# Will this change to a Trainium2 kernel pass its check?

The kernel runs 3 model parts in a row (whispe, codegen350, persimmon) on the 8 cores of one Trainium2 chip. It is written with Tile and Bass and kept as a source tree under src/, which a build step joins into one file. The check builds it, runs it in the instruction-level simulator with the race detector on, and compares the outputs with a reference. The source before the change passes.

## The change

~~~diff
--- a/src/codegen350/ffn.py
+++ b/src/codegen350/ffn.py
@@ -46,7 +46,7 @@
     if (n, T) == (0, 0):
         K.pe.wait_ge(S.mg, i + 1)
     ffn.down(K, i, n, T, terms(K, b)[1], start=False)
-    sent = [((S.sent_p0, 64), (S.sent_p1, 32))[b]] if n == 0 else []
+    sent = [((S.sent_p0, 64), (S.sent_q1, 32))[b]] if n == 0 else []
     ffn.keep(K, i, n, T, mem.part[:, b, T, 512 * n : 512 * n + 512], sent)
 def deal(K, b, n):
     S, mem, i, half = K.sem, K.mem, ROUND[b], slice(512 * n, 512 * n + 512)
--- a/src/codegen350/loads.py
+++ b/src/codegen350/loads.py
@@ -1,5 +1,5 @@
 from src.common.stream import by_chunk, chunked, gated
-BEHIND = {8: "r_mix0", 10: "r_mix1"}
+BEHIND = {8: ("sent_m0", 1), 11: ("sent_m1", 1)}
 def loads(K):
     m, w = K.mem, lambda n: K.ins["codegen350_" + n]
     wu, wd = by_chunk(w("w_up")), w("w_down").rearrange("(k p) n -> p k n", p=128)
--- a/src/codegen350/order.py
+++ b/src/codegen350/order.py
@@ -15,14 +15,16 @@
     heads(K, 0)
     K.pool.wait_ge(*quadnorm.arrived(K, 4))
     before.deal(K, 2)
-    fuse.chunk(K, 2)
+    for k in (2, 3):
+        fuse.chunk(K, k)
     heads(K, 1)
     before_out.send(K, 0)
     before_out.send(K, 1)
-    fuse.upper(K, 3)
+    for k in (4, 5):
+        fuse.upper(K, k)
     ffn.up(K, 1, 0)
     ffn.gelu(K, 1, 0)
-    for k in (4, 5):
+    for k in (6, 7):
         fuse.upper(K, k)
     K.pe.wait_ge(S.rr, 4)
     K.pe.wait_ge(S.ev, 6)
@@ -34,7 +36,7 @@
     K.act.preload_act_table_set("exp_and_others")
     K.pe.wait_ge(S.ve, 2)
     scores.maxima_row(K, HEADS, 3, 1, on_dve=True)
-    for k in (3, 4, 5):
+    for k in (4, 5, 6, 7):
         fuse.lower(K, k)
     ffn.hidden(K, 1, 0, 0)
     qkv.wait_heads(K)
@@ -60,14 +62,12 @@
     scores.maxima_row(K, HEADS, 4, 0, on_dve=True)
     softmax.piece(K, HEADS, 4, 0, 0)
     softmax.piece(K, HEADS, 4, 0, 1)
-    fuse.chunk(K, 6)
     before_out.add(K, 2)
     K.pool.wait_ge(S.r_p[3][1], exchange.HERE)
     before_out.send(K, 2)
     softmax.values(K, HEADS, 4, 0, 0)
     softmax.values(K, HEADS, 4, 0, 1)
     ffn.mixed(K, 0)
-    fuse.chunk(K, 7)
     ffn.hidden(K, 0, 0, 0)
     ffn.hidden(K, 0, 0, 1)
     out.add(K, 1)
--- a/src/common/exchange.py
+++ b/src/common/exchange.py
@@ -10,10 +10,10 @@
     K.pool.remote_sem_update_broadcast(sem, K.sem.sent)
 def _send(K, dst, src, arrival, sent, **pattern):
     K.pool.remote_dma_broadcast_einops(dst, src, remote_sem=arrival, local_sem=sent, **pattern)
-def gather(K, dst, src, arrival):
-    _send(K, dst, src, arrival, K.sem.sent, repeat="R p f -> S p R f")
-def deal_tokens(K, dst, src, arrival):
-    _send(K, dst, src, arrival, K.sem.sent, rearrange="R (S p) T c -> S (T p) R c")
+def gather(K, dst, src, arrival, sent):
+    _send(K, dst, src, arrival, sent, repeat="R p f -> S p R f")
+def deal_tokens(K, dst, src, arrival, sent):
+    _send(K, dst, src, arrival, sent, rearrange="R (S p) T c -> S (T p) R c")
 def deal_rows(K, dst, src, arrival, sent):
     _send(K, dst, src, arrival, sent, rearrange="R (S p) T f -> S (R p) T f")
 def place_rows(K, dst, src, arrival):
--- a/src/common/quadnorm.py
+++ b/src/common/quadnorm.py
@@ -41,7 +41,7 @@
     K.act.wait_ge(S.tq, q + 1)
     K.act.copy(out=m.hT[:, q, :], in_=out).then_inc(S.hs, 1)
     K.pool.wait_ge(S.hs, q + 1)
-    gather(K, m.every[:, slot], m.hT[:, q, :], S.r_h[q])
+    gather(K, m.every[:, slot], m.hT[:, q, :], S.r_h[q], S.sent_h[q])
 def gathered(K, slot, c):
     j, u = divmod(c, 2)
     at = 32 * (4 * u + j)
--- a/src/common/sems.py
+++ b/src/common/sems.py
@@ -11,7 +11,7 @@
     rq sw t2 r1 rr vt vtt ve
     sq fa fu bc br be bs bu
     f3 y3
-    sent sent_p0 sent_p1 sent_y got0 got0b got1 got20 got21 got22 got23 fin
+    sent sent_m0 sent_m1 sent_h0 sent_h3 sent_h4 sent_h5 sent_p0 sent_p1 sent_q1 sent_y got0 got0b got1 got20 got21 got22 got23 fin
 """.split()
 REMOTE = """
     hello
@@ -30,6 +30,8 @@
             setattr(self, name, tc.alloc_semaphore(name))
         for name in REMOTE:
             setattr(self, name, tc.alloc_semaphore(name, fresh=True))
+        self.sent_m = [self.sent_m0, self.sent_m1, self.sent]
+        self.sent_h = [self.sent_h0, self.sent, self.sent, self.sent_h3, self.sent_h4, self.sent_h5]
         self.got2 = [getattr(self, f"got2{n}") for n in range(4)]
         self.r_mix = [getattr(self, f"r_mix{b}") for b in range(3)]
         self.r_h = [getattr(self, f"r_h{q}") for q in range(6)]
--- a/src/common/stream.py
+++ b/src/common/stream.py
@@ -1,4 +1,4 @@
-from src.common.exchange import HERE
+from src.common.exchange import SENT
 from src.common.sems import RING
 def stream(K, first, loads, depth=RING):
     ring = K.sem.ring
@@ -11,8 +11,8 @@
             K.sp.wait_ge(ring[(k - depth) % RING], 16 * ((k - depth) // RING + 1))
         K.sp.dma_start(out=dst, in_=src).then_inc(ring[k % RING], 16)
 def gated(K, loads, behind):
-    for at, name in behind.items():
-        loads[at] = (*loads[at], (getattr(K.sem, name), HERE))
+    for at, (name, sends) in behind.items():
+        loads[at] = (*loads[at], (getattr(K.sem, name), SENT * sends))
     return loads
 def landed(K, k):
     return K.sem.ring[k % RING], 16 * (k // RING + 1)
--- a/src/persimmon/config.py
+++ b/src/persimmon/config.py
@@ -3,10 +3,9 @@
 NAME = "persimmon_"
 CHUNKS, TILES, PIECES = 8, 8, 4
 DOWN = (2, 3, 4, 5, 6, 7, 0, 1)
-WD = [(k, n) for n in range(4) for k in (2, 4, 6, 0)]
 BLOCK = 5
 TILE0 = 20
-LOADS = [*(f"wu{c + 8 * f}" for c in range(8) for f in range(2)), *(f"wd{k}{n}" for k, n in WD), "bd"]
+LOADS = [*(f"wu{c + 8 * f}" for c in range(8) for f in range(2)), *(f"wd{k}{n}" for k in DOWN for n in range(2)), "bd"]
 def load(name):
     return len(FIRST) + len(SECOND) + LOADS.index(name)
 
--- a/src/persimmon/ffn.py
+++ b/src/persimmon/ffn.py
@@ -25,14 +25,12 @@
         K.dve.wait_ge(S.dn, 20)
     split = r.rearrange("q (s T p) -> q s T p", T=2, s=8)
     K.dve.tensor_tensor(out=halves_first(hid(K)[:, m, :]), in0=split, in1=split, op=ALU.mult).then_inc(S.sq, 1)
-def wait_weights(K, n, T, half):
-    if T == 0:
-        for k in DOWN[4 * half : 4 * half + 4 : 2]:
-            K.pe.wait_ge(*landed(K, load(f"wd{k}{n}")))
 def down_first(K, n, T):
     if (n, T) == (0, 0):
         K.pe.wait_ge(K.sem.sq, 6)
-    wait_weights(K, n, T, 0)
+        for k in DOWN[:4]:
+            for half in range(2):
+                K.pe.wait_ge(*landed(K, load(f"wd{k}{half}")))
     ffn.down(K, BLOCK, n, T, terms(K)[:4], stop=False)
 def terms(K):
     return [(hid(K)[:, k, :], K.mem.wd3[:, k, :]) for k in DOWN]
@@ -40,10 +38,12 @@
     S, mem = K.sem, K.mem
     if (n, T) == (0, 0):
         K.pe.wait_ge(S.sq, 8)
-    wait_weights(K, n, T, 1)
+        for k in DOWN[4:]:
+            for half in range(2):
+                K.pe.wait_ge(*landed(K, load(f"wd{k}{half}")))
     ffn.down(K, BLOCK, n, T, terms(K)[4:], start=False)
     part = mem.part[:].rearrange("p T a c -> p T (a c)")
-    sent = [(S.sent_p0, 96), (S.sent_p1, 64)] if n == 0 else []
+    sent = [(S.sent_p0, 96), (S.sent_p1, 32)] if n == 0 else []
     cols = slice(512 * n, 512 * n + 512)
     ffn.keep(K, BLOCK, n, T, part[:, T, cols], sent)
     if T == 1:
--- a/src/persimmon/loads.py
+++ b/src/persimmon/loads.py
@@ -1,15 +1,18 @@
-from src.common.kit import quarter, row
+from src.common.kit import row
 from src.common.stream import gated
-from src.persimmon.config import WD
-BEHIND = {1: "r_h0", 6: "r_h4", 19: "r_h5"}
+from src.persimmon.config import DOWN
+BEHIND = {2: ("sent_h0", 1), 9: ("sent_q1", 2), 13: ("sent_h3", 1), 17: ("sent_h4", 1), 28: ("sent_h5", 1)}
 def loads(K):
     S, m, w = K.sem, K.mem, lambda n: K.ins["persimmon_" + n]
     wu = w("w_up").rearrange("(f j p u) n -> p (f j) u n", f=2, j=4, u=2)
     wd = w("w_down").rearrange("(k p) n -> p k n", p=128)
-    gates = {0: [(S.fu, 8)], 2: [(S.q, 9), (S.tab, 1)], 4: [(S.q, 9)], 6: [(S.zp, 3)]}
+    gates = {0: [(S.fu, 8)], 1: [(S.fu, 8)], 2: [(S.q, 9), (S.tab, 1)], 3: [(S.q, 9)], 4: [(S.q, 9)], 5: [(S.q, 9)]}
     out = [
         *[(m.wu3[:, c], wu[:, c // 2, c % 2]) for low in range(8) for c in (low, low + 8)],
-        *[(m.wd3[:, k : k + 2, quarter(n, 512)], wd[:, k : k + 2, quarter(n, 512)], *gates[k]) for k, n in WD],
+        *[
+            (m.wd3[:, k, cols], wd[:, k, cols], *gates.get(k, [(S.zp, 3)]))
+            for k in DOWN for cols in (slice(0, 1024), slice(1024, 2048))
+        ],
         (m.bd3[:], row(w("b_down")), (S.dn, 12)),
     ]
     return gated(K, out, BEHIND)
--- a/src/schedule.py
+++ b/src/schedule.py
@@ -28,10 +28,13 @@
     landed_rows(K, K.sp, (0, 1), K.sem.got0)
 def finish(K):
     S = K.sem
-    K.pool.wait_ge(S.sent, 15 * SENT)
+    K.pool.wait_ge(S.sent, 9 * SENT)
+    for sem in (S.sent_m0, S.sent_m1, S.sent_h0, S.sent_h3, S.sent_h4, S.sent_h5):
+        K.pool.wait_ge(sem, SENT)
+    K.pool.wait_ge(S.sent_q1, 2 * SENT)
     K.pool.wait_ge(S.sent_y, 9 * 8)
     K.pool.wait_ge(S.sent_p0, 6 * SENT)
-    K.pool.wait_ge(S.sent_p1, 4 * SENT)
+    K.pool.wait_ge(S.sent_p1, 2 * SENT)
     landed_on(K, K.dve, 1)
     landed_on(K, K.dve, 2)
     landed_on(K, K.act, 3)
--- a/src/whispe/ffn.py
+++ b/src/whispe/ffn.py
@@ -35,5 +35,5 @@
     ffn.keep(K, b, n, T, mem.part[:, b % 2, T, 512 * n : 512 * n + 512], sent)
 def deal(K, b, n):
     S, mem, half = K.sem, K.mem, slice(512 * n, 512 * n + 512)
-    ffn.deal(K, b, n, mem.pe[:, b, :, half], mem.part[:, b % 2, :, half], S.r_p[b][n], (S.sent_p0, S.sent_p1)[b % 2])
+    ffn.deal(K, b, n, mem.pe[:, b, :, half], mem.part[:, b % 2, :, half], S.r_p[b][n], (S.sent_p0, S.sent_q1)[b % 2])
 
--- a/src/whispe/oproj.py
+++ b/src/whispe/oproj.py
@@ -8,7 +8,7 @@
     S, m = K.sem, K.mem
     mix(K, HEADS, b, b)
     K.pool.wait_ge(S.mix, b + 1)
-    deal_tokens(K, m.mixg[:, b], m.mix[:, b], S.r_mix[b])
+    deal_tokens(K, m.mixg[:, b], m.mix[:, b], S.r_mix[b], S.sent_m[b])
 def turn(K, b):
     S, m = K.sem, K.mem
     out = quadnorm.chain_bank(K, b).bitcast(BF)[:, 640:896]
~~~

## Review

The diff splits the send semaphores and adds sent_q1, sent_m0, sent_m1 and four sent_h names. Starting from those names, which lines of src/ increment or wait on a send semaphore before the change?

~~~text
$ grep -rnE 'sent|SENT|deal_tokens|gather\(|deal_rows|place_rows|BEHIND|gated' src
src/schedule.py:5:from src.common.exchange import SENT
src/schedule.py:31:    K.pool.wait_ge(S.sent, 15 * SENT)
src/schedule.py:32:    K.pool.wait_ge(S.sent_y, 9 * 8)
src/schedule.py:33:    K.pool.wait_ge(S.sent_p0, 6 * SENT)
src/schedule.py:34:    K.pool.wait_ge(S.sent_p1, 4 * SENT)
src/common/stream.py:13:def gated(K, loads, behind):
src/common/fold.py:1:from src.common.exchange import HERE, place_rows
src/common/fold.py:22:    place_rows(K, dst, K.mem.y[:, f, :], K.sem.r_y[f])
src/common/quadnorm.py:44:    gather(K, m.every[:, slot], m.hT[:, q, :], S.r_h[q])
src/common/ffn.py:1:from src.common.exchange import deal_rows
src/common/ffn.py:29:def keep(K, i, n, T, dst, sent=()):
src/common/ffn.py:32:    for gate in sent:
src/common/ffn.py:36:def deal(K, i, n, dst, src, arrival, sent):
src/common/ffn.py:40:    deal_rows(K, dst, src, arrival, sent)
src/common/exchange.py:4:HERE, PLACED, SENT = 16, 64, 16
src/common/exchange.py:6:    K.pool.remote_sem_update_broadcast(K.sem.hello, K.sem.sent, bir_kernel_barrier=CORES)
src/common/exchange.py:10:    K.pool.remote_sem_update_broadcast(sem, K.sem.sent)
src/common/exchange.py:11:def _send(K, dst, src, arrival, sent, **pattern):
src/common/exchange.py:12:    K.pool.remote_dma_broadcast_einops(dst, src, remote_sem=arrival, local_sem=sent, **pattern)
src/common/exchange.py:13:def gather(K, dst, src, arrival):
src/common/exchange.py:14:    _send(K, dst, src, arrival, K.sem.sent, repeat="R p f -> S p R f")
src/common/exchange.py:15:def deal_tokens(K, dst, src, arrival):
src/common/exchange.py:16:    _send(K, dst, src, arrival, K.sem.sent, rearrange="R (S p) T c -> S (T p) R c")
src/common/exchange.py:17:def deal_rows(K, dst, src, arrival, sent):
src/common/exchange.py:18:    _send(K, dst, src, arrival, sent, rearrange="R (S p) T f -> S (R p) T f")
src/common/exchange.py:19:def place_rows(K, dst, src, arrival):
src/common/exchange.py:25:            rows[rank], src, remote_sem=arrival, local_sem=K.sem.sent_y, pid=to.peer_pid, routing_id=to.peer_routing_id, dma_engine_mask=dma_engine_bitmask_d2d()
src/common/sems.py:14:    sent sent_p0 sent_p1 sent_y got0 got0b got1 got20 got21 got22 got23 fin
src/whispe/ffn.py:34:    sent = [(S.sent_p0, 32)] if b == 2 and n == 0 else []
src/whispe/ffn.py:35:    ffn.keep(K, b, n, T, mem.part[:, b % 2, T, 512 * n : 512 * n + 512], sent)
src/whispe/ffn.py:38:    ffn.deal(K, b, n, mem.pe[:, b, :, half], mem.part[:, b % 2, :, half], S.r_p[b][n], (S.sent_p0, S.sent_p1)[b % 2])
src/whispe/oproj.py:3:from src.common.exchange import HERE, deal_tokens
src/whispe/oproj.py:11:    deal_tokens(K, m.mixg[:, b], m.mix[:, b], S.r_mix[b])
src/persimmon/ffn.py:2:from src.common.exchange import HERE, deal_rows
src/persimmon/ffn.py:46:    sent = [(S.sent_p0, 96), (S.sent_p1, 64)] if n == 0 else []
src/persimmon/ffn.py:48:    ffn.keep(K, BLOCK, n, T, part[:, T, cols], sent)
src/persimmon/ffn.py:54:        deal_rows(K, landing(K, n), part[:, :, cols], S.r_l[n], S.sent)
src/persimmon/loads.py:2:from src.common.stream import gated
src/persimmon/loads.py:4:BEHIND = {1: "r_h0", 6: "r_h4", 19: "r_h5"}
src/persimmon/loads.py:15:    return gated(K, out, BEHIND)
(48 lines in all)
~~~

The list showed persimmon/ffn.py:46 waiting for 96 and 64, and no codegen350 lines. From the first hunk, which semaphores does codegen350/ffn.py increment in its deals, and what do its tiles wait on?

~~~text
$ cat -n src/codegen350/ffn.py | sed -n '1,60p'
1	from src.codegen350.config import CHUNKS, HEADS, ROUND, load
2	from src.common import ffn, quadnorm
3	from src.common.softmax import mix
4	from src.common.kit import BF, halves_first
5	from src.common.stream import landed
6	NUMBER = {(b, pair): 12 + 4 * b + 2 * pair for b in range(2) for pair in range(2)}
7	def up(K, b, pair, tiles=(0, 1)):
8	    if (b, pair) == (0, 0):
9	        K.pe.wait_ge(*quadnorm.arrived(K, 3))
10	        for j in range(4):
11	            K.pe.wait_ge(*landed(K, load(f"wu{j}")))
12	    for e in tiles:
13	        ffn.up(K, NUMBER[b, pair] + e, 2 * pair + e, K.mem.wu2, CHUNKS, lambda c: quadnorm.gathered(K, b, c))
14	def gelu(K, b, pair):
15	    K.act.wait_ge(K.sem.dn, 12)
16	    for e in range(2):
17	        m = 2 * pair + e
18	        ffn.gelu(K, NUMBER[b, pair] + e, K.mem.colb[:, 2 + e, 2 + pair : 3 + pair], K.mem.hid[:, b, m, :])
19	def turn_mix(K, b):
20	    S, m, r = K.sem, K.mem, ROUND[b]
21	    out = m.bank(HEADS.mix_bank).bitcast(BF)[:, 640:896]
22	    K.pe.wait_ge(S.mix, r + 1)
23	    for T in range(2):
24	        ins = K.pe.transpose(out[:, 128 * T : 128 * T + 128], m.mix[:, r, T, :], m.ident[:])
25	    ins.then_inc(S.mt, 1)
26	    K.act.wait_ge(S.mt, r + 1)
27	    K.act.copy(out=halves_first(m.mixT[:, b, :]), in_=out.rearrange("q (s T p) -> q s T p", s=8, T=2)).then_inc(S.mg, 1)
28	def mixed(K, b):
29	    mix(K, HEADS, ROUND[b], b)
30	def terms(K, b):
31	    return [(K.mem.hid[:, b, k, :], K.mem.wd2[:, k, :]) for k in range(4)], [(K.mem.mixT[:, b, :], K.mem.wo2)]
32	def hidden(K, b, n, pair):
33	    i, rows = ROUND[b], terms(K, b)[0]
34	    if (i, n, pair) == (3, 0, 0):
35	        for name in ("wo", "wd0", "wd1", "wd2", "wd3"):
36	            K.pe.wait_ge(*landed(K, load(name)))
37	    if (i, n, pair) == (3, 1, 0):
38	        K.pe.wait_ge(K.sem.ge, 20)
39	    if (i, n, pair) == (4, 1, 0):
40	        K.pe.wait_ge(K.sem.ex, 24)
41	    K.pe.wait_ge(K.sem.ge, NUMBER[b, pair] + 2)
42	    for T in range(2):
43	        ffn.down(K, i, n, T, rows[2 * pair : 2 * pair + 2], start=pair == 0, stop=False)
44	def down(K, b, n, T):
45	    S, mem, i = K.sem, K.mem, ROUND[b]
46	    if (n, T) == (0, 0):
47	        K.pe.wait_ge(S.mg, i + 1)
48	    ffn.down(K, i, n, T, terms(K, b)[1], start=False)
49	    sent = [((S.sent_p0, 64), (S.sent_p1, 32))[b]] if n == 0 else []
50	    ffn.keep(K, i, n, T, mem.part[:, b, T, 512 * n : 512 * n + 512], sent)
51	def deal(K, b, n):
52	    S, mem, i, half = K.sem, K.mem, ROUND[b], slice(512 * n, 512 * n + 512)
53	    ffn.deal(K, i, n, mem.pe[:, b, :, half], mem.part[:, b, :, half], S.r_p[i][n], (S.sent_p0, S.sent_p1)[b])
~~~

The diff swaps the load gates in codegen350/loads.py and moves the second to index 11. Which loads stand at indices 8, 10 and 11, which waits do they carry and where do they land?

~~~text
$ cat -n src/codegen350/loads.py | sed -n '1,50p'
1	from src.common.stream import by_chunk, chunked, gated
2	BEHIND = {8: "r_mix0", 10: "r_mix1"}
3	def loads(K):
4	    m, w = K.mem, lambda n: K.ins["codegen350_" + n]
5	    wu, wd = by_chunk(w("w_up")), w("w_down").rearrange("(k p) n -> p k n", p=128)
6	    out = [
7	        *[(chunked(t[:]), by_chunk(w(n))) for t, n in ((m.wq2, "w_q"), (m.wk2, "w_k"), (m.wv2, "w_v"))],
8	        (m.wo2[:], w("w_o")[:, :]),
9	        *[(chunked(m.wu2[:])[:, j], wu[:, j]) for j in range(4)],
10	        *[(m.wd2[:, k], wd[:, k]) for k in range(4)],
11	    ]
12	    return gated(K, out, BEHIND)
~~~

The diff moves fuse.upper for chunks 3 to 7 and fuse.lower for chunks 3, 6 and 7 in codegen350/order.py. What stands ahead of each moved part before the change?

~~~text
$ cat -n src/codegen350/order.py | sed -n '1,80p'
1	from src.codegen350 import ffn, out, qkv
2	from src.codegen350.config import HEADS
3	from src.common import exchange, quadnorm, scores, softmax
4	from src.persimmon import fuse
5	from src.persimmon import norm as next_norm
6	from src.whispe import order as before
7	from src.whispe import out as before_out
8	def layer(K):
9	    S = K.sem
10	    ffn.up(K, 0, 0)
11	    ffn.gelu(K, 0, 0)
12	    quadnorm.turn(K, 4, 1)
13	    ffn.up(K, 0, 1)
14	    ffn.gelu(K, 0, 1)
15	    heads(K, 0)
16	    K.pool.wait_ge(*quadnorm.arrived(K, 4))
17	    before.deal(K, 2)
18	    fuse.chunk(K, 2)
19	    heads(K, 1)
20	    before_out.send(K, 0)
21	    before_out.send(K, 1)
22	    fuse.upper(K, 3)
23	    ffn.up(K, 1, 0)
24	    ffn.gelu(K, 1, 0)
25	    for k in (4, 5):
26	        fuse.upper(K, k)
27	    K.pe.wait_ge(S.rr, 4)
28	    K.pe.wait_ge(S.ev, 6)
29	    K.pe.wait_ge(S.hs, 5)
30	    scores.score_half(K, HEADS, 3, 1, 0, banks=(5, 6))
31	    scores.score_half(K, HEADS, 3, 1, 1, after=12)
32	    ffn.up(K, 1, 1)
33	    ffn.gelu(K, 1, 1)
34	    K.act.preload_act_table_set("exp_and_others")
35	    K.pe.wait_ge(S.ve, 2)
36	    scores.maxima_row(K, HEADS, 3, 1, on_dve=True)
37	    for k in (3, 4, 5):
38	        fuse.lower(K, k)
39	    ffn.hidden(K, 1, 0, 0)
40	    qkv.wait_heads(K)
41	    softmax.piece(K, HEADS, 3, 1, 0)
42	    softmax.piece(K, HEADS, 3, 1, 1)
43	    ffn.hidden(K, 1, 1, 0)
44	    softmax.values(K, HEADS, 3, 1, 0)
45	    softmax.piece(K, HEADS, 3, 1, 2)
46	    softmax.values(K, HEADS, 3, 1, 1)
47	    softmax.piece(K, HEADS, 3, 1, 3)
48	    ffn.hidden(K, 1, 0, 1)
49	    softmax.values(K, HEADS, 3, 1, 2)
50	    softmax.values(K, HEADS, 3, 1, 3)
51	    ffn.mixed(K, 1)
52	    ffn.hidden(K, 1, 1, 1)
53	    ffn.turn_mix(K, 1)
54	    scores.score_half(K, HEADS, 4, 0, 0, banks=(5, 6))
55	    for n in range(2):
56	        for T in range(2):
57	            ffn.down(K, 1, n, T)
58	        ffn.deal(K, 1, n)
59	    scores.score_half(K, HEADS, 4, 0, 1, banks=(5, 6))
60	    scores.maxima_row(K, HEADS, 4, 0, on_dve=True)
61	    softmax.piece(K, HEADS, 4, 0, 0)
62	    softmax.piece(K, HEADS, 4, 0, 1)
63	    fuse.chunk(K, 6)
64	    before_out.add(K, 2)
65	    K.pool.wait_ge(S.r_p[3][1], exchange.HERE)
66	    before_out.send(K, 2)
67	    softmax.values(K, HEADS, 4, 0, 0)
68	    softmax.values(K, HEADS, 4, 0, 1)
69	    ffn.mixed(K, 0)
70	    fuse.chunk(K, 7)
71	    ffn.hidden(K, 0, 0, 0)
72	    ffn.hidden(K, 0, 0, 1)
73	    out.add(K, 1)
74	    next_norm.read(K)
75	    ffn.turn_mix(K, 0)
76	    ffn.hidden(K, 0, 1, 0)
77	    quadnorm.combine(K, 5)
78	    next_norm.finish(K)
79	    ffn.hidden(K, 0, 1, 1)
80	    ffn.down(K, 0, 0, 0)
~~~

codegen350/ffn.py:49-53, ROUND[b] and whispe/ffn.py:38 show the part slots and their deal semaphores; the 12 loads of codegen350/loads.py hold index 8 = wd0 and 11 = wd3, and order.py shows chunks 3 to 7 moved. Open hazards: memory under wd2, wu3 and wd3, fuse banks and buffers, gate cycles on sp, counts. Where are these tiles placed?

~~~text
$ grep -rnE 'wd3|wu3|wd2\b|mem\.Reg|alloc|offset|wf\b|lw\b|ROUND =|fuse\.' src
src/common/arena.py:18:A3, END_A3 = lay(BASE, ("wd3", [128, 8, 2048], BF))
src/common/arena.py:29:    ("wo2", [128, 1024], BF), ("wu2", [128, 8, 512], BF), ("wd2", [128, 4, 1024], BF),
src/common/arena.py:31:D, END_D = lay(END_C, ("wu3", [128, 16, 1024], BF))
src/common/arena.py:52:assert A3["wd3"][2] + 6 * 4096 <= A["wq1"][2]
src/common/arena.py:61:                t = nc.alloc_sbuf_tensor_at(name, shape, dtype, offset=at)
src/common/sems.py:28:        self.ring = [tc.alloc_semaphore(f"ring{i}") for i in range(RING)]
src/common/sems.py:30:            setattr(self, name, tc.alloc_semaphore(name))
src/common/sems.py:32:            setattr(self, name, tc.alloc_semaphore(name, fresh=True))
src/whispe/order.py:119:            fuse.chunk(K, m // 2)
src/whispe/order.py:131:            fuse.columns(K)
src/persimmon/fuse.py:11:    K.act.activation(out=m.tmp3[:, c % 4, :], in_=m.wu3[:, 8 + c, :], func=ACT.Copy, scale=m.colb[:, u, GAIN + 4 + j : GAIN + 5 + j]).then_inc(S.fa, 1)
src/persimmon/fuse.py:20:    K.dve.scalar_tensor_tensor(out=m.w3[:, c, :], in0=m.wu3[:, c, :], scalar=g0, in1=m.tmp3[:, c % 4, :], op0=ALU.mult, op1=ALU.add).then_inc(S.fu, 1)
src/persimmon/fuse.py:40:                    m.bank(n)[32 * g : 32 * g + 32], lhsT=m.bcol[:, c, :], rhs=m.wu3[:, c, 512 * n : 512 * n + 512], start=s == 0, stop=s == 3
src/persimmon/order.py:6:    fuse.bias_sum(K)
src/persimmon/ffn.py:38:    return [(hid(K)[:, k, :], K.mem.wd3[:, k, :]) for k in DOWN]
src/persimmon/loads.py:11:        *[(m.wu3[:, c], wu[:, c // 2, c % 2]) for low in range(8) for c in (low, low + 8)],
src/persimmon/loads.py:12:        *[(m.wd3[:, k : k + 2, quarter(n, 512)], wd[:, k : k + 2, quarter(n, 512)], *gates[k]) for k, n in WD],
src/build.py:89:            self.edits.append((n.lineno, n.col_offset, n.end_col_offset, new))
src/build.py:95:                self.edit(n.lineno, n.col_offset, n.id, new)
src/build.py:103:                        self.edits.append((a.lineno, a.col_offset, a.end_col_offset, f"{a.name} as {self.prefix}{short}"))
src/build.py:105:                        self.edits.append((a.lineno, a.col_offset, a.end_col_offset, f"{a.name}, {short} as {self.prefix}{short}"))
src/build.py:108:            self.edits.append((n.lineno, n.col_offset, n.end_col_offset, "global " + ", ".join(self.prefix + x for x in n.names)))
src/build.py:112:            self.edit(n.lineno, line.index(n.name.encode(), line.index(b"class " if isinstance(n, ast.ClassDef) else b"def ", n.col_offset) + 4), n.name, self.prefix + n.name)
src/codegen350/config.py:5:ROUND = {1: 3, 0: 4}
src/codegen350/config.py:7:LOADS = "wq wk wv wo wu0 wu1 wu2 wu3 wd0 wd1 wd2 wd3".split()
src/codegen350/order.py:18:    fuse.chunk(K, 2)
src/codegen350/order.py:22:    fuse.upper(K, 3)
src/codegen350/order.py:26:        fuse.upper(K, k)
src/codegen350/order.py:38:        fuse.lower(K, k)
src/codegen350/order.py:63:    fuse.chunk(K, 6)
src/codegen350/order.py:70:    fuse.chunk(K, 7)
src/codegen350/order.py:85:    fuse.bias_rows(K)
src/codegen350/ffn.py:31:    return [(K.mem.hid[:, b, k, :], K.mem.wd2[:, k, :]) for k in range(4)], [(K.mem.mixT[:, b, :], K.mem.wo2)]
src/codegen350/ffn.py:35:        for name in ("wo", "wd0", "wd1", "wd2", "wd3"):
src/codegen350/loads.py:10:        *[(m.wd2[:, k], wd[:, k]) for k in range(4)],
~~~

The moved calls of codegen350/order.py are fuse.chunk, fuse.upper and fuse.lower, imported from src.persimmon. Which buffers, PSUM banks, semaphore counts and load waits does each of them use for chunk k?

~~~text
$ cat -n src/persimmon/fuse.py | sed -n '1,70p'
1	from src.common.kit import ACT, ALU
2	from src.common.stream import landed
3	from src.persimmon.config import load
4	GAIN, BIAS, UP = 8, 16, 4
5	def upper(K, c):
6	    S, m = K.sem, K.mem
7	    j, u = divmod(c, 2)
8	    K.act.wait_ge(*landed(K, load(f"wu{8 + c}")))
9	    if c >= 4:
10	        K.act.wait_ge(S.fu, c - 3)
11	    K.act.activation(out=m.tmp3[:, c % 4, :], in_=m.wu3[:, 8 + c, :], func=ACT.Copy, scale=m.colb[:, u, GAIN + 4 + j : GAIN + 5 + j]).then_inc(S.fa, 1)
12	def lower(K, c):
13	    S, m = K.sem, K.mem
14	    j, u = divmod(c, 2)
15	    K.dve.wait_ge(*landed(K, load(f"wu{c}")))
16	    if c == 0:
17	        K.dve.wait_ge(S.zp, 3)
18	    K.dve.wait_ge(S.fa, c + 1)
19	    g0 = m.colb[:, u, GAIN + j : GAIN + j + 1]
20	    K.dve.scalar_tensor_tensor(out=m.w3[:, c, :], in0=m.wu3[:, c, :], scalar=g0, in1=m.tmp3[:, c % 4, :], op0=ALU.mult, op1=ALU.add).then_inc(S.fu, 1)
21	def chunk(K, c):
22	    upper(K, c)
23	    lower(K, c)
24	def columns(K):
25	    m = K.mem
26	    src = m.colb[:, 0:2, BIAS : BIAS + 8].rearrange("p u r -> p r u").unsqueeze(3).broadcast_to([128, 8, 2, 32])
27	    K.dve.tensor_copy(out=m.bcol[:].rearrange("p (r u) x -> p r u x", u=2), in_=src).then_inc(K.sem.bc, 1)
28	def bias_rows(K):
29	    S, m = K.sem, K.mem
30	    K.pe.wait_ge(S.bc, 1)
31	    K.pe.wait_ge(S.ea, 8)
32	    K.pe.wait_ge(S.ev, 8)
33	    for n in range(2):
34	        for s in range(4):
35	            for g in range(4):
36	                c = 4 * s + g
37	                if n == 0:
38	                    K.pe.wait_ge(*landed(K, load(f"wu{c}")))
39	                ins = K.pe.matmul(
40	                    m.bank(n)[32 * g : 32 * g + 32], lhsT=m.bcol[:, c, :], rhs=m.wu3[:, c, 512 * n : 512 * n + 512], start=s == 0, stop=s == 3
41	                )
42	        ins.then_inc(S.br, 1)
43	    for n in range(2):
44	        K.act.wait_ge(S.br, n + 1)
45	        K.act.copy(out=m.brow[:, 512 * n : 512 * n + 512], in_=m.bank(n)).then_inc(S.be, 1)
46	def bias_sum(K):
47	    S, m, out = K.sem, K.mem, K.mem.bank(7)[:, 0:8]
48	    K.pe.wait_ge(S.be, 2)
49	    for t in range(8):
50	        ins = K.pe.matmul(out[:, t : t + 1], lhsT=m.brow[:, 128 * t : 128 * t + 128], rhs=m.ones[:, 0:1], start=True, stop=True)
51	    ins.then_inc(S.bs, 1)
52	    K.dve.wait_ge(S.bs, 1)
53	    up = m.colb[:, 2:4, UP : UP + 4].rearrange("p v r -> p r v")
54	    K.dve.scalar_tensor_tensor(
55	        out=m.bup3[:].rearrange("p (r v) -> p r v", v=2), in0=out.rearrange("p (r v) -> p r v", v=2), scalar=1.0 / 32, in1=up, op0=ALU.mult, op1=ALU.add
56	    ).then_inc(S.bu, 1)
~~~

fuse.py:9-10 waits S.fu at c-3 for the tmp3 slot, and the new order gives upper 6 and 7 counts 3 and 4 from lowers 2 and 3 ahead of it, so that edge closes no cycle. Placement is set in src/common/arena.py: which tiles share bytes with w3 chunks 3 to 7, tmp3 and wd3?

~~~text
$ cat -n src/common/arena.py | sed -n '1,80p'
1	from math import prod
2	from concourse import mybir
3	from src.common.kit import BF, F32
4	BASE, TOP = 16512, 229344
5	def lay(at, *rows):
6	    plan = {}
7	    for name, shape, dtype in rows:
8	        plan[name] = (shape, dtype, at)
9	        at += (prod(shape[1:]) * (4 if dtype == F32 else 2) + 31) // 32 * 32
10	    return plan, at
11	A, END_A = lay(
12	    BASE,
13	    ("x", [128, 6, 1024], BF), ("h1", [128, 8, 768], BF),
14	    ("wq1", [128, 8, 128], BF), ("wk1", [128, 8, 128], BF), ("wv1", [128, 8, 128], BF),
15	    ("bv1", [1, 128], BF), ("bo1", [1, 1024], BF),
16	)
17	A2, _ = lay(BASE, ("tmp3", [128, 4, 1024], BF), ("wide", [128, 2, 4, 128], BF))
18	A3, END_A3 = lay(BASE, ("wd3", [128, 8, 2048], BF))
19	B, END_B = lay(END_A, ("wo1", [128, 8, 1024], BF), ("wu1", [128, 8, 512], BF), ("wd1", [128, 4, 1024], BF))
20	B2, END_B2 = lay(
21	    END_A,
22	    ("w3", [128, 8, 1024], BF),
23	    ("turn_q", [128, 2, 256], BF), ("turn_1", [128, 2, 256], F32), ("turn_2", [128, 2, 256], F32), ("turn_v", [128, 256], BF),
24	    ("relu3", [128, 4, 256], F32), ("bd3", [1, 2048], BF), ("brow", [128, 1024], BF),
25	)
26	C, END_C = lay(
27	    END_B,
28	    ("wq2", [128, 8, 128], BF), ("wk2", [128, 8, 128], BF), ("wv2", [128, 8, 128], BF),
29	    ("wo2", [128, 1024], BF), ("wu2", [128, 8, 512], BF), ("wd2", [128, 4, 1024], BF),
30	)
31	D, END_D = lay(END_C, ("wu3", [128, 16, 1024], BF))
32	E, END_E = lay(
33	    END_D,
34	    ("ident", [128, 128], BF), ("ones", [128, 128], BF), ("sel", [128, 2, 32], BF),
35	    ("quad", [128, 4, 32], F32), ("mask_qk", [128, 128], BF), ("mask_kq", [128, 128], BF),
36	    ("swap", [128, 128], BF), ("s16", [128, 16], F32), ("s32", [128, 32], F32), ("half", [128, 1], F32),
37	    ("veca", [9, 256], BF), ("vecb", [24, 256], BF), ("cola", [128, 4, 9], F32), ("colb", [128, 4, 24], F32),
38	    ("bd12", [33, 1024], BF),
39	    ("vecq", [128, 256], BF), ("spread", [128, 128], BF), ("tableq", [128, 4, 256], BF),
40	    ("cos", [128, 512], BF), ("sin", [128, 512], BF), ("rcos", [128, 4, 16], BF), ("rsin", [128, 4, 16], BF),
41	    ("stat1", [128, 6, 2, 6], F32), ("mv1", [128, 6, 2], F32), ("rstd1", [128, 6], F32),
42	    ("qn", [128, 768], BF), ("kn", [128, 768], BF), ("qa", [128, 2, 768], BF), ("ka", [128, 2, 768], BF), ("v", [128, 6, 2, 65], BF),
43	    ("mcol", [128, 2, 4], BF), ("mpart", [128, 2, 2], BF), ("pT", [128, 4, 2, 256], BF), ("rsum", [128, 4], F32),
44	    ("mix", [128, 5, 2, 128], BF), ("mixT", [128, 2, 256], BF), ("mixg", [32, 3, 8, 128], BF), ("mixgT", [128, 2, 8, 32], BF), ("xq", [128, 3, 256], BF), ("z", [128, 3, 256], F32),
45	    ("stat", [128, 6, 6], F32), ("mv", [128, 6, 2], F32), ("var", [128, 6], F32), ("rstd", [128, 6], F32),
46	    ("cent", [128, 2, 256], F32), ("hq", [128, 2, 256], BF), ("hT", [128, 6, 256], BF),
47	    ("every", [128, 3, 8, 256], BF), ("hid", [128, 2, 4, 256], BF), ("part", [128, 2, 2, 1024], BF), ("pe", [128, 3, 2, 1024], BF),
48	    ("y", [128, 5, 256], BF), ("y3", [128, 4, 128], BF),
49	)
50	E1, _ = lay(E["mixg"][2], ("bcol", [128, 16, 32], BF), ("bup3", [128, 8], F32))
51	PRELUDE = ("s16", "s32")
52	assert A3["wd3"][2] + 6 * 4096 <= A["wq1"][2]
53	assert END_A3 <= END_A and END_B2 <= END_B and END_E <= TOP, (END_A3 - END_A, END_B2 - END_B, END_E - TOP)
54	class Arena:
55	    def __init__(self, nc, stack):
56	        stack.enter_context(nc.sbuf_tensor("arena", [128, TOP - BASE], mybir.dt.uint8))
57	        self.psum = stack.enter_context(nc.psum_tensor("banks", [128, 8 * 512], F32))
58	        self.placed = []
59	        for plan in (A, A2, A3, B, B2, C, D, E, E1):
60	            for name, (shape, dtype, at) in plan.items():
61	                t = nc.alloc_sbuf_tensor_at(name, shape, dtype, offset=at)
62	                setattr(self, name, t)
63	                if name not in PRELUDE:
64	                    self.placed.append(t)
65	    def bank(self, i, n=1):
66	        return self.psum[:, 512 * i : 512 * (i + n)]
~~~

arena.py places wu3 and wd2 apart from other tiles; tmp3 ends 8192 bytes above BASE under wd3 0 and 1, which keep S.fu 8; w3 spans the bytes of wo1. Open: the gate cycles on sp. From the fuse.chunk hit at whispe/order.py:119, where do turns 0 and 3, the deals and chunks 0 and 1 stand?

~~~text
$ cat -n src/whispe/order.py | sed -n '70,145p'
70	    steps = [
71	        (piece, 0), (piece, 1),
72	        (values, 0), (piece, 2), (unit, 1, 1, 0),
73	        (values, 1), (piece, 3), (unit, 1, 1, 1),
74	        (values, 2), (piece, 4), (unit, 2, 0, 0),
75	        (values, 3), (piece, 5), (K.pe.wait_ge, S.colv, 2), (row, 1, 7),
76	        (values, 4), (values, 5), (mix, 0),
77	        (piece, 6), (piece, 7), (unit, 2, 0, 1),
78	        (piece, 8), (unit, 2, 1, 0), (values, 6),
79	        (values, 7), (piece, 9), (unit, 2, 1, 1),
80	        (values, 8), (piece, 10),
81	        (values, 9), (piece, 11), (oproj.turn, K, 0),
82	        (values, 10), (row, 2), (vectors.quad_tables, K),
83	        (values, 11), (mix, 1), (oproj.project, K, 0),
84	        (piece, 12), (piece, 13),
85	        (piece, 14), (norm,), (values, 12),
86	        (values, 13), (piece, 15),
87	        (values, 14), (piece, 16),
88	        (values, 15), (piece, 17), (quadnorm.turn, K, 0, 0),
89	        (values, 16), (values, 17), (mix, 2),
90	    ]
91	    for step, *what in steps:
92	        step(*what)
93	def blocks(K):
94	    K.pe.wait_ge(K.sem.tq4, 2)
95	    oproj.turn(K, 1)
96	    consts.warm(K, 5, 0)
97	    oproj.project(K, 1)
98	    consts.warm(K, 10, 0)
99	    for m in range(4):
100	        ffn.up(K, 0, m)
101	        if m == 0:
102	            quadnorm.combine(K, 1)
103	            oproj.finish(K, 1)
104	        if m == 2:
105	            quadnorm.turn(K, 1, 1)
106	            oproj.turn(K, 2)
107	        if m == 3:
108	            oproj.project(K, 2)
109	    ffn.down_first(K, 0)
110	    quadnorm.combine(K, 2)
111	    oproj.finish(K, 2)
112	    pieces(K, 0)
113	    deal(K, 0)
114	    for m in range(4):
115	        ffn.up(K, 1, m)
116	        if m == 0:
117	            quadnorm.turn(K, 2, 2)
118	        if m % 2:
119	            fuse.chunk(K, m // 2)
120	    tables.widen(K)
121	    ffn.down_first(K, 1)
122	    pieces(K, 1)
123	    deal(K, 1)
124	    out.add(K, 0)
125	    next_norm.read(K, 0)
126	    for m in range(4):
127	        ffn.up(K, 2, m)
128	        if m == 0:
129	            quadnorm.combine(K, 3)
130	            next_norm.finish(K, 0)
131	            fuse.columns(K)
132	        if m == 1:
133	            tables.turn(K)
134	        if m == 2:
135	            quadnorm.turn(K, 3, 0)
136	    ffn.down_first(K, 2)
137	    out.add(K, 1)
138	    next_norm.read(K, 1)
139	    pieces(K, 2)
140	    quadnorm.combine(K, 4)
141	    next_norm.finish(K, 1)
142	def pieces(K, b):
143	    for n, T in ffn.PIECES:
144	        ffn.down(K, b, n, T)
145	def deal(K, b):
~~~

The order file at 119 has chunks ahead of codegen350. The send counts and gates still need their callers and orders: where are whispe's quadnorm turns and deals issued, and where do the load streams start?

~~~text
$ grep -rnE 'quadnorm\.(turn|combine)|turn\(K|\bdeal\(K|S\.(zp|fu|fa|tab)\b|sem\.(zp|q|tab)\b|S\.q,|stream\(|down_first\(|down_last\(|\bWD\b|place_rows\(|update\(|flag\(' src
src/schedule.py:19:    stream.stream(K, 0, first_loads.first_loads(K))
src/schedule.py:21:    stream.stream(K, first.load("wo0"), whispe_weights[:2])
src/schedule.py:23:    stream.stream(K, first.load("wo2"), whispe_weights[2:])
src/schedule.py:24:    stream.stream(K, first.load("xq0"), first_loads.own_tokens(K))
src/schedule.py:25:    stream.stream(K, second.load("wq"), second_loads.loads(K))
src/schedule.py:26:    stream.stream(K, third.load("wu0"), third_loads.loads(K))
src/common/stream.py:3:def stream(K, first, loads, depth=RING):
src/common/fold.py:22:    place_rows(K, dst, K.mem.y[:, f, :], K.sem.r_y[f])
src/common/quadnorm.py:34:def turn(K, q, slot):
src/common/ffn.py:36:def deal(K, i, n, dst, src, arrival, sent):
src/common/exchange.py:19:def place_rows(K, dst, src, arrival):
src/whispe/norm_in.py:22:def turn(K, i):
src/whispe/order.py:14:        norm_in.turn(K, i)
src/whispe/order.py:21:        norm_in.turn(K, i)
src/whispe/order.py:28:        norm_in.turn(K, i)
src/whispe/order.py:68:        quadnorm.combine(K, 0)
src/whispe/order.py:88:        (values, 15), (piece, 17), (quadnorm.turn, K, 0, 0),
src/whispe/order.py:95:    oproj.turn(K, 1)
src/whispe/order.py:102:            quadnorm.combine(K, 1)
src/whispe/order.py:105:            quadnorm.turn(K, 1, 1)
src/whispe/order.py:106:            oproj.turn(K, 2)
src/whispe/order.py:109:    ffn.down_first(K, 0)
src/whispe/order.py:110:    quadnorm.combine(K, 2)
src/whispe/order.py:113:    deal(K, 0)
src/whispe/order.py:117:            quadnorm.turn(K, 2, 2)
src/whispe/order.py:121:    ffn.down_first(K, 1)
src/whispe/order.py:123:    deal(K, 1)
src/whispe/order.py:129:            quadnorm.combine(K, 3)
src/whispe/order.py:133:            tables.turn(K)
src/whispe/order.py:135:            quadnorm.turn(K, 3, 0)
src/whispe/order.py:136:    ffn.down_first(K, 2)
src/whispe/order.py:140:    quadnorm.combine(K, 4)
src/whispe/order.py:145:def deal(K, b):
src/whispe/order.py:147:        ffn.deal(K, b, n)
src/whispe/ffn.py:20:def down_first(K, b):
src/whispe/ffn.py:36:def deal(K, b, n):
src/whispe/ffn.py:38:    ffn.deal(K, b, n, mem.pe[:, b, :, half], mem.part[:, b % 2, :, half], S.r_p[b][n], (S.sent_p0, S.sent_p1)[b % 2])
src/whispe/qkv.py:22:        ins.then_inc(S.q, 1)
src/whispe/qkv.py:33:    ins.then_inc(S.q, 1)
src/whispe/qkv.py:36:    K.act.wait_ge(S.q, 3 * b + max(x + 1, 2))
(69 lines in all)
~~~

The finish hunk of schedule.py splits 15 sends into 9 plus 6. From that hunk, how does schedule.py order the layers, when does it issue the load stream on sp, and what else waits there?

~~~text
$ cat -n src/schedule.py | sed -n '1,75p'
1	from src.codegen350 import config as second
2	from src.codegen350 import loads as second_loads
3	from src.codegen350 import order as codegen350
4	from src.common import consts, quadnorm, stream, vectors
5	from src.common.exchange import SENT
6	from src.common.outputs import landed_rows, store
7	from src.persimmon import config as third
8	from src.persimmon import loads as third_loads
9	from src.persimmon import order as persimmon
10	from src.persimmon.out import landed_on
11	from src.whispe import config as first
12	from src.whispe import loads as first_loads
13	from src.whispe import order as whispe
14	def prelude(K):
15	    consts.first_vectors(K)
16	    consts.units(K)
17	    consts.masks(K)
18	def weights(K):
19	    stream.stream(K, 0, first_loads.first_loads(K))
20	    whispe_weights = first_loads.loads(K)
21	    stream.stream(K, first.load("wo0"), whispe_weights[:2])
22	    vectors.small_loads(K)
23	    stream.stream(K, first.load("wo2"), whispe_weights[2:])
24	    stream.stream(K, first.load("xq0"), first_loads.own_tokens(K))
25	    stream.stream(K, second.load("wq"), second_loads.loads(K))
26	    stream.stream(K, third.load("wu0"), third_loads.loads(K))
27	    K.sp.wait_ge(*quadnorm.arrived(K, 5))
28	    landed_rows(K, K.sp, (0, 1), K.sem.got0)
29	def finish(K):
30	    S = K.sem
31	    K.pool.wait_ge(S.sent, 15 * SENT)
32	    K.pool.wait_ge(S.sent_y, 9 * 8)
33	    K.pool.wait_ge(S.sent_p0, 6 * SENT)
34	    K.pool.wait_ge(S.sent_p1, 4 * SENT)
35	    landed_on(K, K.dve, 1)
36	    landed_on(K, K.dve, 2)
37	    landed_on(K, K.act, 3)
38	    K.pool.nop().then_inc(S.fin, 1)
39	    K.act.nop().then_inc(S.fin, 1)
40	def layers(K):
41	    S, m = K.sem, K.mem
42	    prelude(K)
43	    done = {(S.got0, 1): [K.y0[:, :]], (S.got0b, 1): [K.y0b[:, :]], (S.got1, 1): [K.y1[:, :]], **{(S.got2[n], 1): [K.y2[n][:, :]] for n in range(4)}, (S.fin, 2): [*(t[:] for t in m.placed), m.psum[:]]}
44	    with K.tc.tile_critical(name="layers", done=done):
45	        weights(K)
46	        whispe.heads(K)
47	        whispe.rounds(K)
48	        whispe.blocks(K)
49	        codegen350.layer(K)
50	        persimmon.layer(K)
51	        finish(K)
52	    store(K)
~~~

whispe/order.py puts turn 0 at 88, deal 1 at 123 and turn 3 at 135, ahead of the moved uppers; the list did not show turn 5. Still open: keep's engine, the S.sent senders, the first down, the semaphore lists. Which lines give these?

~~~text
$ grep -rnE 'quadnorm\.turn\(K, [45]|turn\(K, 5|down_first\(|down_last|ffn\.down|ffn\.keep|for gate in|wait_ge\(\*gate|wait_ge\(S\.(fu|zp),|RING =|^    (rq|sq|f3|hello|r_)|signal\(|_ready\(|def send|K\.sem\.sent\b|S\.sent\b' src
src/schedule.py:31:    K.pool.wait_ge(S.sent, 15 * SENT)
src/common/stream.py:6:        for gate in gates:
src/common/stream.py:7:            K.sp.wait_ge(*gate)
src/common/fold.py:20:def send_rows(K, f, dst):
src/common/ffn.py:32:    for gate in sent:
src/common/ffn.py:33:        eng.wait_ge(*gate)
src/common/exchange.py:6:    K.pool.remote_sem_update_broadcast(K.sem.hello, K.sem.sent, bir_kernel_barrier=CORES)
src/common/exchange.py:10:    K.pool.remote_sem_update_broadcast(sem, K.sem.sent)
src/common/exchange.py:14:    _send(K, dst, src, arrival, K.sem.sent, repeat="R p f -> S p R f")
src/common/exchange.py:16:    _send(K, dst, src, arrival, K.sem.sent, rearrange="R (S p) T c -> S (T p) R c")
src/common/sems.py:1:RING = 8
src/common/sems.py:11:    rq sw t2 r1 rr vt vtt ve
src/common/sems.py:12:    sq fa fu bc br be bs bu
src/common/sems.py:13:    f3 y3
src/common/sems.py:17:    hello
src/common/sems.py:18:    r_mix0 r_mix1 r_mix2
src/common/sems.py:19:    r_h0 r_h1 r_h2 r_h3 r_h4 r_h5
src/common/sems.py:20:    r_p00 r_p01 r_p10 r_p11 r_p20 r_p21 r_p30 r_p31 r_p40 r_p41
src/common/sems.py:21:    r_l0 r_l1 r_l2 r_l3
src/common/sems.py:22:    r_c0
src/common/sems.py:23:    r_y0 r_y1 r_y2 r_y3 r_y4
src/common/sems.py:24:    r_z0 r_z1 r_z2 r_z3
src/whispe/order.py:109:    ffn.down_first(K, 0)
src/whispe/order.py:121:    ffn.down_first(K, 1)
src/whispe/order.py:136:    ffn.down_first(K, 2)
src/whispe/order.py:144:        ffn.down(K, b, n, T)
src/whispe/ffn.py:20:def down_first(K, b):
src/whispe/ffn.py:26:        ffn.down(K, b, n, T, terms(K, b)[:2], stop=False)
src/whispe/ffn.py:33:    ffn.down(K, b, n, T, terms(K, b)[2:], start=False)
src/whispe/ffn.py:35:    ffn.keep(K, b, n, T, mem.part[:, b % 2, T, 512 * n : 512 * n + 512], sent)
src/whispe/out.py:7:def send(K, b):
src/whispe/oproj.py:41:    K.dve.wait_ge(S.zp, b + 1)
src/persimmon/fuse.py:10:        K.act.wait_ge(S.fu, c - 3)
src/persimmon/fuse.py:17:        K.dve.wait_ge(S.zp, 3)
src/persimmon/order.py:21:            ffn.down_first(K, n, T)
src/persimmon/order.py:27:            ffn.down(K, n, T)
src/persimmon/ffn.py:32:def down_first(K, n, T):
src/persimmon/ffn.py:36:    ffn.down(K, BLOCK, n, T, terms(K)[:4], stop=False)
src/persimmon/ffn.py:44:    ffn.down(K, BLOCK, n, T, terms(K)[4:], start=False)
src/persimmon/ffn.py:48:    ffn.keep(K, BLOCK, n, T, part[:, T, cols], sent)
(52 lines in all)
~~~

The stream and keep hunks leave the writer of part open. From the keep definition listed at common/ffn.py:29, which engine passes the send gates, on which T, and what does deal wait for before it sends?

~~~text
$ cat -n src/common/ffn.py | sed -n '1,45p'
1	from src.common.exchange import deal_rows
2	from src.common.kit import ACT, halves_first
3	def slot_of(K, t):
4	    return K.mem.bank(t % 4 // 2)[:, 256 * (t % 2) : 256 * (t % 2) + 256]
5	def bank_of(K, d):
6	    return K.mem.bank(d - 14 if d in (14, 15) else 2 + d % 4)
7	def up(K, t, m, weight, chunks, rhs):
8	    S = K.sem
9	    if t >= 4 and t % 2 == 0:
10	        K.pe.wait_ge(S.ge, t - 2)
11	    for c in range(chunks):
12	        ins = K.pe.matmul(slot_of(K, t), lhsT=weight[:, c, 128 * m : 128 * m + 128], rhs=rhs(c), start=c == 0, stop=c == chunks - 1)
13	    ins.then_inc(S.up, 1)
14	def gelu(K, t, bias, hid):
15	    K.act.wait_ge(K.sem.up, t + 2 - t % 2)
16	    K.act.activation(out=halves_first(hid), in_=slot_of(K, t), func=ACT.Gelu_apprx_tanh, bias=bias).then_inc(K.sem.ge, 1)
17	def down(K, i, n, T, terms, start=True, stop=True):
18	    S, d = K.sem, 4 * i + 2 * n + T
19	    e = d // 2
20	    if e >= 2 and start:
21	        K.pe.wait_ge((S.ea, S.ev)[T], e - 1)
22	    for k, (l, r) in enumerate(terms):
23	        ins = K.pe.matmul(
24	            bank_of(K, d), lhsT=l[:, 128 * T : 128 * T + 128], rhs=r[:, 512 * n : 512 * n + 512],
25	            start=start and k == 0, stop=stop and k == len(terms) - 1,
26	        )
27	    if stop:
28	        ins.then_inc(S.dn, 1)
29	def keep(K, i, n, T, dst, sent=()):
30	    S, d = K.sem, 4 * i + 2 * n + T
31	    eng = (K.act, K.dve)[T]
32	    for gate in sent:
33	        eng.wait_ge(*gate)
34	    eng.wait_ge(S.dn, d + 1)
35	    (K.act.copy if T == 0 else K.dve.tensor_copy)(out=dst, in_=bank_of(K, d)).then_inc((S.ea, S.ev)[T], 1)
36	def deal(K, i, n, dst, src, arrival, sent):
37	    S, e = K.sem, 2 * i + n
38	    K.pool.wait_ge(S.ea, e + 1)
39	    K.pool.wait_ge(S.ev, e + 1)
40	    deal_rows(K, dst, src, arrival, sent)
~~~

The result showed keep on act for T 0 and dve for T 1, with deal waiting for both S.ea and S.ev. It did not show turn 5, the loop order in persimmon/order.py, every S.sent caller or a semaphore limit; these stay open. Does the changed kernel pass with them?

## Verdict

1. The change splits send semaphores, gates loads on local sends, reorders wd3 loads and advances fuse chunks 3 to 7.
2. Part slots: codegen350 b=1 waited for sent_p1 32 and now waits for sent_q1 32, the two deals of whispe b=1. Persimmon waits for sent_p1 32, the codegen350 b=1 deals; those follow S.ea and S.ev (common/ffn.py:38-39), hence the keeps that waited for sent_q1. No other deal reaches these counts.
3. tmp3: upper 6 and 7 wait for S.fu 3 and 4 (fuse.py:9-10). Chunks 2 and 3 now stand ahead, so no cycle arises and each slot is read before reuse.
4. w3 covers wo1 (arena.py:19-22). Lower 0 waits for S.zp 3 on dve, ahead of the moved lowers. wu3 and wd2 share no bytes with another tile there.
5. wd3 0 and 1 cover tmp3 and keep S.fu 8; 2 keeps S.q 9 and S.tab 1; 3 to 5 keep S.q 9; 6 and 7 keep S.zp 3.
6. Deadlock on sp weighs most. Load 9 needs deal 1 (whispe/order.py:123) and load 13 needs turn 3 (line 135), both ahead of uppers 4 and 6. Chunk 1 needs load 3, behind turn 0 (line 88). Turn 4 stands at codegen350/order.py:12, ahead of the moved uppers; its gate is on load 17, the second wd3 load.
7. Open: turn 5 against load 28, persimmon's loop order, the remaining 9 sends and the semaphore limit. They are likely harmless. The kernel likely passes.

Forecast: passes.

## The check

~~~text
tile_stack_whispe_codegen350_persimmon.py: 40 modules, 1511 lines
Relative error of output 0 in the simulator: 3.332e-03
Relative error of output 1 in the simulator: 4.742e-03
Relative error of output 2 in the simulator: 5.692e-03
1 passed
~~~

## What the pass rests on

The check passed, so the points left open did no harm in this run. The split leaves S.sent_p1 with the two sends of codegen350 b=1, 2 times SENT 16 = 32. Does the run stop if persimmon/ffn.py asks for the old 64 again?

The count 32 on S.sent_p1 in src/persimmon/ffn.py guards the overwrite of part against the two deals of codegen350 b=1. The two deals of whispe b=1 now increment S.sent_q1 instead, so 2 times 16 = 32 is all that S.sent_p1 can reach. With the old 64, act (T 0) and dve (T 1) should wait for ever in keep at n 0, and the persimmon block should not finish: a deadlock of the run.

~~~diff
--- a/src/persimmon/ffn.py
+++ b/src/persimmon/ffn.py
@@ -43,7 +43,7 @@
                 K.pe.wait_ge(*landed(K, load(f"wd{k}{half}")))
     ffn.down(K, BLOCK, n, T, terms(K)[4:], start=False)
     part = mem.part[:].rearrange("p T a c -> p T (a c)")
-    sent = [(S.sent_p0, 96), (S.sent_p1, 32)] if n == 0 else []
+    sent = [(S.sent_p0, 96), (S.sent_p1, 64)] if n == 0 else []
     cols = slice(512 * n, 512 * n + 512)
     ffn.keep(K, BLOCK, n, T, part[:, T, cols], sent)
     if T == 1:
~~~

The deadlock should come in the simulator run, not at the build: the message should name semaphore sent_p1, with a wait for 64 that stands at 32.

~~~text
tile_stack_whispe_codegen350_persimmon.py: 40 modules, 1511 lines
E   concourse.bass_interp.DeadlockException: Deadlock detected!
Core 2 deadlocked waiting for Sem144 (ea), sem=10 is_ge 11 in I-4422
Core 2 deadlocked waiting for Sem186 (got20), sem=0 is_ge 1 in I-6511:  SP EventSemaphore wait:S[got1]>=1 wait:S[got20]>=1  layer=timed_kernel
Core 2 deadlocked waiting for Sem180 (sent_p1), sem=32 is_ge 64 in I-4406
Core 2 deadlocked waiting for Sem180 (sent_p1), sem=32 is_ge 64 in I-4419
Core 2 deadlocked waiting for Sem144 (ea), sem=10 is_ge 11 in I-4450
(cores stuck: [0, 1, 2, 3, 4, 5, 6, 7]; every core's waits and its program are in check.log)
1 failed
~~~

## Why

The change moves the two whispe b=1 deals to sent_q1, so only the two codegen350 b=1 deals still add to sent_p1, 2 times 16. At n 0, persimmon/ffn.py now waits for sent_p1 32 before part is rewritten, and the changed kernel passed. With 64 there, the run deadlocked with sent_p1 at 32. That bears out that 64 is out of reach, not that the wait at 32 is needed against a race. The runs do not isolate the new load gates, the wd3 order or the moved fuse chunks.

In these versions, persimmon's wait on sent_p1 held where its count equalled what the earlier deals add to that semaphore, 64 for four before the split and 32 for two after it, while 64 against two deadlocked.

Read before the verdict: src/codegen350/ffn.py:1-60, src/codegen350/loads.py:1-50, src/codegen350/order.py:1-80, src/persimmon/fuse.py:1-70, src/common/arena.py:1-80, src/whispe/order.py:70-145, src/schedule.py:1-75, src/common/ffn.py:1-45.
